# Will this change to a Trainium2 kernel pass its check?

The kernel runs 3 model parts in a row (gemma1b, dsv2, olmo1) on the 8 cores of one Trainium2 chip. It is written with Tile and Bass and kept as a source tree under src/, which a build step joins into one file. The check builds it, runs it in the instruction-level simulator with the race detector on, and compares the outputs with a reference. The source before the change passes.

## The change

~~~diff
--- a/src/gemma1b/turn_x.py
+++ b/src/gemma1b/turn_x.py
@@ -16,13 +16,16 @@
     e = ts(k.dve, out, src, gain, ALU.mult) if kt in SHARE else activate(k, out, src, ACT.Copy, scale=gain)
     k.banks.free[b] = e
     k.m.setdefault("xT", []).append(e)
+def _rest(n):
+    return range(4 * n, min(4 * n + 4, KT))
 def turn_rest(k, n, bank):
-    tiles_ = range(4 * n, min(4 * n + 4, KT))
     k.pe.wait(k.m["x"][2], k.banks.free[bank])
-    for kt in tiles_:
-        t = turn(k, k.banks.turn(bank, 128, 128, 128 * (kt - 4 * n)), k.sb["x_tok"][:, 2, bass.ds(kt, 128, step=KT)], k.c["ident"], mark=kt == tiles_[-1])
-    k.act.wait(t, k.m["g_a"])
-    for kt in tiles_:
+    for kt in _rest(n):
+        k.m["rest", n] = turn(k, k.banks.turn(bank, 128, 128, 128 * (kt - 4 * n)), k.sb["x_tok"][:, 2, bass.ds(kt, 128, step=KT)],
+                              k.c["ident"], mark=kt == _rest(n)[-1])
+def evict_rest(k, n, bank):
+    k.act.wait(k.m["rest", n], k.m["g_a"])
+    for kt in _rest(n):
         src, gain = k.banks.turn(bank, 128, 128, 128 * (kt - 4 * n)), k.g["g_a"][:, kt : kt + 1]
         e = activate(k, k.sb["xT"][:, kt, 256:384], src, ACT.Copy, scale=gain)
     k.banks.free[bank] = e
--- a/src/phases/attention.py
+++ b/src/phases/attention.py
@@ -13,9 +13,9 @@
     inputs.load_tables(k)
     act_tables.use(k, "exp")
     consts.fill(k)
+    inputs.load_own(k)
     inputs.pad(k)
     consts.load_gains(k)
-    inputs.load_own(k)
     consts.load_rotation(k)
     d_inputs.load_small(k)
     consts.load_tables(k)
@@ -27,9 +27,8 @@
     for k0 in (0, 3, 6):
         inputs.load_up(k, "w_gate", 0, k0, k0 + 3)
     inputs.load_x48(k)
-    for k0 in (0, 3, 6):
+    for k0 in (0, 3):
         inputs.load_up(k, "w_up", 0, k0, k0 + 3)
-    inputs.load_up(k, "w_gate", 1, 0, 9)
 def turn_and_project_keys(k):
     warm(k, 8, 5)
     consts.first_gain(k)
@@ -59,35 +58,43 @@
     qkv.project(k, "q", 0)
     qkv.scales(k, "q", 0)
     tables.build_queries(k, 1, 0)
+    turn_x.token_scales(k, 0, 2)
+    warm(k, 2, 6)
     qkv.turn_rotated(k, "k", 0, 0)
+    warm(k, 2, 6)
+    qkv.rotate(k, "q", 0, 0)
     qkv.turn_rotated(k, "k", 1, 1)
-    qkv.rotate(k, "q", 0, 0)
+    qkv.project(k, "v", 0)
+    qkv.values(k, 0)
     turn_x.token_squares(k, 2)
-    turn_x.token_scales(k, 0, 3)
+    qkv.turn_rotated(k, "q", 0, 0)
     turn_x.turn_rest(k, 0, 6)
-    qkv.project(k, "v", 0)
-    qkv.turn_rotated(k, "q", 0, 0)
-    qkv.values(k, 0)
     turn_x.turn_rest(k, 1, 4)
     attend.scores(k, 0, 2)
     attend.softmax(k, 0, 2)
     qkv.project(k, "v", 1)
-    turn_x.turn_rest(k, 2, 6)
     qkv.values(k, 1)
+    turn_x.evict_rest(k, 0, 6)
+    turn_x.evict_rest(k, 1, 4)
+    warm(k, 4, 3)
+    attend.turn_probs(k, 0, 5)
+    turn_x.turn_rest(k, 2, 3)
+    turn_x.evict_rest(k, 2, 3)
+    warm(k, 2, 2)
+    attend.mix(k, 0, 7)
     turn_x.token_ew(k, 2, 3)
-    qkv.project(k, "k", 2)
-    attend.turn_probs(k, 0, 5)
-    qkv.scales(k, "k", 2)
-    attend.mix(k, 0, 7)
-    qkv.project(k, "q", 1)
     out.partial(k, 0, ((0, 0, 3, False), (2, 3, 2, True), (3, 5, 2, False), (5, 7, 2, True)))
 def second_queries(k):
+    qkv.project(k, "k", 2)
+    qkv.scales(k, "k", 2)
+    turn_x.own_ew(k, 1, 7)
     qkv.rotate(k, "k", 2, 1)
-    turn_x.own_ew(k, 1, 7)
+    qkv.project(k, "q", 1)
     tables.build_queries(k, 1, 1)
     qkv.scales(k, "q", 1)
     qkv.rotate(k, "q", 1, 0)
     qkv.project(k, "v", 2)
+    turn_x.token_scales(k, 2, 3)
     qkv.turn_rotated(k, "k", 2, 1)
     qkv.values(k, 2)
     consts.turn_gains(k, 5)
@@ -108,8 +115,9 @@
     first_loads(k)
     turn_and_project_keys(k)
     first_queries(k)
-    inputs.load_up(k, "w_up", 1, 0, 9, k.m["w parts", 0].ready)
-    d_inputs.load_kv(k)
+    inputs.load_up(k, "w_up", 0, 6, 9, k.m["w parts", 0].ready)
+    for name in ("w_gate", "w_up"):
+        inputs.load_up(k, name, 1, 0, 9)
     second_queries(k)
     residual(k)
     act_tables.use(k, "gelu")
--- a/src/phases/mlp.py
+++ b/src/phases/mlp.py
@@ -4,7 +4,8 @@
 from src.gemma1b import attend, finish, inputs, mlp, out
 UP = ((0, 2), (1, 3))
 def stream_for_dsv2(k):
-    inputs.load_down(k, 0, 3, k.m["hT", 1].ready)
+    d_inputs.load_kv(k, k.m["hT", 0])
+    inputs.load_down(k, 0, 3)
     inputs.load_down(k, 3, 7)
     d_inputs.load_tiles(k, "w_q", 0, 16, [k.m["head scale", "q", 1], k.m["xo"]])
     d_inputs.load_tiles(k, "w_lift", 0, 4)
@@ -28,7 +29,7 @@
         up(g, j)
         for step in last_group(k, n):
             step()
-        for i in {2: (0,), 3: (1,), 4: (2, 3), 5: (4, 5), 6: (6,), 7: (7,), 8: (8,)}.get(n, ()):
+        for i in {7: (0, 1), 8: (2, 3), 9: (4,), 10: (5, 6), 11: (7,), 12: (8,)}.get(n, ()):
             fold.fold_tile(k, "wkv", i)
     act_tables.use(k, "exp")
     d_inputs.pad(k, [k.m["x1", 2], k.m["y_attn", 1]])
~~~

## Review

Nothing has been printed beyond the diff, which reorders loads, splits turn_rest into a PE part and an ACT part, and moves projections. This read asks what order of phases and loads src/phases/attention.py sets before the change.

~~~text
$ cat -n src/phases/attention.py | sed -n '1,80p'
1	from src.common import act_tables, consts
2	from src.common.warm import warm
3	from src.dsv2 import inputs as d_inputs
4	from src.gemma1b import attend, inputs, out, qkv, tables, turn_x
5	def first_loads(k):
6	    k.read_core_index()
7	    consts.load_ident(k)
8	    inputs.load_x(k, 0)
9	    consts.load_gain(k)
10	    inputs.load_x(k, 1)
11	    inputs.load_head_gains(k)
12	    inputs.load_keys(k)
13	    inputs.load_tables(k)
14	    act_tables.use(k, "exp")
15	    consts.fill(k)
16	    inputs.pad(k)
17	    consts.load_gains(k)
18	    inputs.load_own(k)
19	    consts.load_rotation(k)
20	    d_inputs.load_small(k)
21	    consts.load_tables(k)
22	    k.exchange.prime()
23	    inputs.load_qkv(k, "w_q", k.m["x"][1])
24	    inputs.load_qkv(k, "w_v")
25	    inputs.load_last_x(k)
26	    inputs.load_out(k)
27	    for k0 in (0, 3, 6):
28	        inputs.load_up(k, "w_gate", 0, k0, k0 + 3)
29	    inputs.load_x48(k)
30	    for k0 in (0, 3, 6):
31	        inputs.load_up(k, "w_up", 0, k0, k0 + 3)
32	    inputs.load_up(k, "w_gate", 1, 0, 9)
33	def turn_and_project_keys(k):
34	    warm(k, 8, 5)
35	    consts.first_gain(k)
36	    turn_x.pick(k)
37	    turn_x.token_squares(k, 0)
38	    for kt in range(9):
39	        turn_x.turn_tile(k, kt)
40	        if kt > 2:
41	            qkv.keys(k, kt - 3)
42	        if kt == 2:
43	            turn_x.token_squares(k, 1)
44	            warm(k, 4, 5)
45	        if kt == 4:
46	            tables.spread_gains(k, 1)
47	        if kt > 4:
48	            tables.build_keys(k, 1, kt - 5)
49	    for kt in range(6, 9):
50	        qkv.keys(k, kt)
51	def first_queries(k):
52	    turn_x.token_ew(k, 0, 2)
53	    turn_x.own_ew(k, 0, 7)
54	    warm(k, 4, 5)
55	    qkv.scales(k, "k", 0)
56	    qkv.rotate(k, "k", 0, 0)
57	    qkv.scales(k, "k", 1)
58	    qkv.rotate(k, "k", 1, 1)
59	    qkv.project(k, "q", 0)
60	    qkv.scales(k, "q", 0)
61	    tables.build_queries(k, 1, 0)
62	    qkv.turn_rotated(k, "k", 0, 0)
63	    qkv.turn_rotated(k, "k", 1, 1)
64	    qkv.rotate(k, "q", 0, 0)
65	    turn_x.token_squares(k, 2)
66	    turn_x.token_scales(k, 0, 3)
67	    turn_x.turn_rest(k, 0, 6)
68	    qkv.project(k, "v", 0)
69	    qkv.turn_rotated(k, "q", 0, 0)
70	    qkv.values(k, 0)
71	    turn_x.turn_rest(k, 1, 4)
72	    attend.scores(k, 0, 2)
73	    attend.softmax(k, 0, 2)
74	    qkv.project(k, "v", 1)
75	    turn_x.turn_rest(k, 2, 6)
76	    qkv.values(k, 1)
77	    turn_x.token_ew(k, 2, 3)
78	    qkv.project(k, "k", 2)
79	    attend.turn_probs(k, 0, 5)
80	    qkv.scales(k, "k", 2)
~~~

The lines gave the old order: turn_rest 0, 1, 2 used banks 6, 4, 6 and token_scales ran once for 0 to 3 after token_squares 2. This read asks how src/gemma1b/turn_x.py waits on and frees the banks, the ew tiles and the scales.

~~~text
$ cat -n src/gemma1b/turn_x.py | sed -n '1,80p'
1	import concourse.bass as bass
2	from src.common.kit import ACT, ALU, F32
3	from src.common.ops import activate, copy, mm, rsqrt, ts, turn
4	from src.gemma1b.config import EPS, KT, OWN
5	SHARE = (0, 2, 4, 6, 8)
6	TURN = (0, 7, 6)
7	def turn_tile(k, kt):
8	    b = TURN[kt % 3]
9	    k.pe.wait(k.m["ident"], k.banks.free[b])
10	    for i in range(2):
11	        k.pe.wait(k.m["x"][i])
12	        t = turn(k, k.banks.turn(b, 128, 128, 128 * i), k.sb["x_tok"][:, i, bass.ds(kt, 128, step=KT)], k.c["ident"], mark=i == 1)
13	    out, src, gain = k.sb["xT"][:, kt, 0:256], k.banks.turn(b, 128, 256), k.g["g_a"][:, kt : kt + 1]
14	    lane = k.dve if kt in SHARE else k.act
15	    lane.wait(t, k.m["g_a"])
16	    e = ts(k.dve, out, src, gain, ALU.mult) if kt in SHARE else activate(k, out, src, ACT.Copy, scale=gain)
17	    k.banks.free[b] = e
18	    k.m.setdefault("xT", []).append(e)
19	def turn_rest(k, n, bank):
20	    tiles_ = range(4 * n, min(4 * n + 4, KT))
21	    k.pe.wait(k.m["x"][2], k.banks.free[bank])
22	    for kt in tiles_:
23	        t = turn(k, k.banks.turn(bank, 128, 128, 128 * (kt - 4 * n)), k.sb["x_tok"][:, 2, bass.ds(kt, 128, step=KT)], k.c["ident"], mark=kt == tiles_[-1])
24	    k.act.wait(t, k.m["g_a"])
25	    for kt in tiles_:
26	        src, gain = k.banks.turn(bank, 128, 128, 128 * (kt - 4 * n)), k.g["g_a"][:, kt : kt + 1]
27	        e = activate(k, k.sb["xT"][:, kt, 256:384], src, ACT.Copy, scale=gain)
28	    k.banks.free[bank] = e
29	    k.m.setdefault("xT rest", []).append(e)
30	def pick(k):
31	    k.m["pick"] = copy(k.dve, k.sb.tiny("pick", [128, 64], F32)[:], k.c["ident"][:, bass.ds(k.dve_pid % 2, 64, step=2)])
32	def token_squares(k, i):
33	    sb = k.sb
34	    if i == 0:
35	        sb.tiny("x_ssq", [128, 3], F32)
36	    k.act.wait(k.m["x"][i])
37	    k.m["x_ssq", i] = activate(k, sb["junk"][:, i, :], sb["x_tok"][:, i, :], ACT.Square, accum=sb["x_ssq"][:, i : i + 1])
38	def token_ew(k, i0, i1):
39	    sb, c = k.sb, slice(i0, i1)
40	    if i0 == 0:
41	        for n in ("x_w", "x_r", "x_ew"):
42	            sb.tiny(n, [128, 3], F32)
43	    k.dve.wait([k.m["x_ssq", i] for i in range(i0, i1)])
44	    a = ts(k.dve, sb["x_w"][:, c], sb["x_ssq"][:, c], 1.0 / 1152, ALU.mult, EPS, ALU.add)
45	    k.dve.wait(a)
46	    b = ts(k.dve, sb["x_ew"][:, c], sb["x_w"][:, c], EPS, ALU.mult)
47	    for i in range(i0, i1):
48	        k.m["ew", i] = b
49	def token_scales(k, i0, i1):
50	    sb, r = k.sb, k.sb["x_r"][:, i0:i1]
51	    k.act.wait([k.m["x_ssq", i] for i in range(i0, i1)], k.m["eps"])
52	    e = rsqrt(k, r, r, sb["x_ssq"][:, i0:i1], 1.0 / 1152, sb["eps"][:])
53	    for i in range(i0, i1):
54	        k.m["r", i] = e
55	def own_ew(k, i, bank):
56	    sb, n = k.sb, 64 * (2 - i)
57	    if i == 0:
58	        sb.tiny("q_ew", [128, 2], F32)
59	    out = k.banks.acc(bank, n, 1)
60	    for part, j in enumerate((0, 1) if i == 0 else (2,)):
61	        k.pe.wait(k.m["ew", j], k.m["pick"], k.banks.free[bank])
62	        t = mm(k, out[64 * part : 64 * part + 64, :], sb["pick"][:], sb["x_ew"][:, j : j + 1], True, True, mark=True)
63	    k.dve.wait(t)
64	    k.m["q ew", i] = k.banks.free[bank] = copy(k.dve, sb["q_ew"][0:n, i : i + 1], out)
65	def own_x(k, bank):
66	    k.pe.wait(k.m["x48"], k.banks.free[bank])
67	    for kt in range(KT):
68	        t = turn(k, k.banks.turn(bank, 128, OWN, OWN * kt), k.sb["x48"][:, 128 * kt : 128 * kt + 128], k.c["ident"][0:48, 0:48], mark=kt == KT - 1)
69	    k.dve.wait(t)
70	    k.m["xo"] = k.banks.free[bank] = copy(k.dve, k.sb["xo"][:], k.banks.turn(bank, 128, 432).rearrange("p (k t) -> p k t", k=KT))
~~~

The read showed turn_rest taking free[bank] on PE and only the eviction renewing it, so after the split banks 6 and 4 keep an old free entry until evict_rest. This read asks which banks and waits qkv.project, values, rotate and turn_rotated use in between.

~~~text
$ cat -n src/gemma1b/qkv.py | sed -n '1,80p'
1	import concourse.bass as bass
2	from src.common.kit import ACT, ALU, F32
3	from src.common.ops import activate, copy, mm, rsqrt, stt, tt, turn
4	from src.gemma1b.config import KT
5	BANK = {("k", 0): 2, ("k", 1): 3, ("k", 2): 4, ("q", 0): 5, ("q", 1): 6, ("v", 0): 7, ("v", 1): 0, ("v", 2): 1}
6	def _mm(k, what, i, kt):
7	    w, n = k.sb[f"w_{what}"][:, kt, :], _rows(what, i)
8	    if what == "q":
9	        x = k.sb["xT"][:, kt, bass.ds(k.pe_parity + 256 * i, n, step=2)]
10	    else:
11	        x = k.sb["xT"][:, kt, 128 * i : 128 * i + 128]
12	    return mm(k, k.banks.acc(BANK[what, i], n, 256), x, w, kt == 0, kt == KT - 1, mark=kt == KT - 1)
13	def keys(k, kt):
14	    k.pe.wait(k.m["xT"][kt], k.m["w_k"], [k.banks.free[BANK["k", i]] for i in range(2)])
15	    for i in range(2):
16	        k.m["proj", "k", i] = _mm(k, "k", i, kt)
17	def project(k, what, i):
18	    late = i == 2 or (what, i) == ("q", 1)
19	    k.pe.wait(k.m["xT rest" if late else "xT"], k.m[f"w_{what}"], k.banks.free[BANK[what, i]])
20	    for kt in range(KT):
21	        k.m["proj", what, i] = _mm(k, what, i, kt)
22	def values(k, i):
23	    bank = BANK["v", i]
24	    k.act.wait(k.m["proj", "v", i], k.m["r", i])
25	    e = activate(k, k.sb["v"][:, i, :], k.banks.acc(bank, 128, 256), ACT.Copy, scale=k.sb["x_r"][:, i : i + 1])
26	    k.banks.free[bank] = e
27	    k.m.setdefault("v", []).append(e)
28	def _rows(what, i):
29	    return 64 if (what, i) == ("q", 1) else 128
30	def _scale(k, what, i):
31	    n, at = _rows(what, i), i + 3 * (what == "q")
32	    return k.sb["h_ssq"][0:n, at : at + 1], k.sb["h_rr"][0:n, at : at + 1]
33	def scales(k, what, i):
34	    sb, n = k.sb, _rows(what, i)
35	    if "h_ssq" not in sb.tensors:
36	        sb.tiny("h_ssq", [128, 5], F32), sb.tiny("h_rr", [128, 5], F32)
37	    src, (ssq, rr) = k.banks.acc(BANK[what, i], n, 256), _scale(k, what, i)
38	    k.act.wait(k.m["proj", what, i], k.m.get("junk"))
39	    a = k.m["junk"] = activate(k, sb["junk"][0:n, 0, 0:256], src, ACT.Square, accum=ssq)
40	    ew, ew_ready = (sb["x_ew"], k.m["ew", i]) if what == "k" else (sb["q_ew"], k.m["q ew", i])
41	    k.act.wait(a, ew_ready)
42	    k.m["head scale", what, i] = rsqrt(k, rr, rr, ssq, 1.0 / 256, ew[0:n, i : i + 1])
43	def rotate(k, what, i, slot):
44	    sb, dve, pool, n = k.sb, k.dve, k.pool, _rows(what, i)
45	    src, (_, rr) = k.banks.acc(BANK[what, i], n, 256), _scale(k, what, i)
46	    dve.wait(k.m["head scale", what, i], k.m["table", what] if what == "k" else k.m["table", what, i], k.m.get(("t free", slot)))
47	    c, s = "c" + what, "s" + what
48	    t1, t2, kr = sb["t1"][0:n, slot, :], sb["t2"][0:n, slot, :], sb["kr"][0:n, slot, :]
49	    stt(dve, t1, src, rr, sb[c][0:n, i, :], ALU.mult, ALU.mult)
50	    a = stt(dve, t2, src, rr, sb[s][0:n, i, :], ALU.mult, ALU.mult)
51	    k.banks.free[BANK[what, i]] = a
52	    pool.wait(a, k.m.get(("kr free", slot)))
53	    tt(pool, kr[:, 0:128], t1[:, 0:128], t2[:, 128:256], ALU.subtract)
54	    k.m["t free", slot] = k.m["kr", what, i] = tt(pool, kr[:, 128:256], t1[:, 128:256], t2[:, 0:128], ALU.add)
55	def turn_rotated(k, what, i, slot):
56	    sb, n, bank = k.sb, _rows(what, i), BANK[what, i]
57	    k.pe.wait(k.m["kr", what, i], k.banks.free[bank])
58	    for half in (0, 1):
59	        t = turn(k, k.banks.turn(bank, 128, n, n * half), sb["kr"][0:n, slot, 128 * half : 128 * half + 128], k.c["ident"][0:n, 0:n], mark=half == 1)
60	    k.m["kr free", slot] = t
61	    k.dve.wait(t)
62	    e = copy(k.dve, sb[f"{what}T"][:, :, 128 * i : 128 * i + n], k.banks.turn(bank, 128, 2 * n).rearrange("p (h t) -> p h t", h=2))
63	    k.banks.free[bank] = e
64	    k.m.setdefault(f"{what}T", []).append(e)
~~~

The lines showed project, values, rotate and turn_rotated each taking a bank from the BANK table of line 5; project and turn_rotated wait on its free entry, while values, rotate and turn_rotated renew it; v 0 uses 7, v 1 uses 0. In the diff, the old order ran project q 1 before out.partial while the new one runs it after own_ew 1. This read asks which banks out.partial and the later steps take, and how "w parts" is set.

~~~text
$ cat -n src/gemma1b/out.py | sed -n '1,80p'
1	from src.common.kit import ALU, F32
2	from src.common.norms import over_tiles, over_tokens, pooled_end, pooled_start, squares, token_scale
3	from src.common.ops import act_copy, copy, mm, tt
4	from src.gemma1b.attend import ROWS
5	from src.gemma1b.config import D, EACH, KT, OWN
6	def partial(k, a, places):
7	    sb, n, src = k.sb, ROWS[a], k.sb[f"w_src{a}"]
8	    k.pe.wait(k.m["mixT", a], k.m["w_o"])
9	    parts = []
10	    for bank, m0, count, on_act in places:
11	        k.pe.wait(k.banks.free[bank])
12	        for m in range(m0, m0 + count):
13	            for half in (0, 1):
14	                t = mm(k, k.banks.acc(bank, 128, n, n * (m - m0)), sb["w_o"][:, half, 128 * m : 128 * m + 128], sb["mixT"][:, half, 128 * a : 128 * a + n],
15	                       half == 0, half == 1, mark=half == 1)
16	        lane = k.act if on_act else k.dve
17	        lane.wait(t)
18	        out = src[:, :, m0 : m0 + count, :].rearrange("p s m t -> p m s t")
19	        y = k.banks.acc(bank, 128, n * count).rearrange("p (m s t) -> p m s t", m=count, s=8)
20	        e = k.banks.free[bank] = act_copy(k, out, y) if on_act else copy(k.dve, out, y)
21	        parts.append(e)
22	    flat = lambda name: sb[f"{name}{a}"][:].rearrange("p s m t -> p s (m t)")
23	    k.m["w parts", a] = k.exchange.scatter(flat("w_dst"), flat("w_src"), "R p S f -> S p R f", after=parts)
24	def over_heads(k, a, bank):
25	    k.pe.wait(k.m["w parts", a], k.banks.free[bank])
26	    n = KT * ROWS[a] // 8
27	    for r in (0, 1):
28	        for h in range(4):
29	            src = k.sb[f"w_dst{a}"][:, 2 * h + r].rearrange("p m t -> p (m t)")
30	            t = mm(k, k.banks.acc(bank, 128, n, n * r), k.c["ident"], src, h == 0, h == 3, mark=h == 3)
31	    k.m["y_attn", a] = t
32	def own(g):
33	    return slice(EACH * g, EACH * g + EACH)
34	def norm_room(k, g):
35	    return k.sb["nsq"][:, :, own(g)], k.sb["yg"][:, :, own(g)]
36	def norm_start(k, g, y, ready, gain):
37	    sq, yg = norm_room(k, g)
38	    a = k.m["norm sq", g] = squares(k, y, ready, sq)
39	    k.dve.wait(a, k.m["gains"])
40	    k.m["norm gained", g] = tt(k.dve, yg, y, over_tokens(gain, EACH), ALU.mult)
41	    return k.m["norm gained", g]
42	def norm_end(k, g, bank):
43	    (sq, yg), scale = norm_room(k, g), k.sb["n_scale"][:, own(g)]
44	    c = token_scale(k, sq, k.m["norm sq", g], scale, D, bank)
45	    k.dve.wait(k.m["norm gained", g], c)
46	    return tt(k.dve, yg, yg, over_tiles(scale, KT), ALU.mult)
47	def _natural(x, count):
48	    return x.rearrange("p k (g t r) -> p g k t r", g=count, r=2)
49	def _gain_first(k, a, y_bank):
50	    sb, first, count = k.sb, 2 * a, 2 - a
51	    cols = slice(EACH * first, EACH * (first + count))
52	    y = k.banks.acc(y_bank, 128, 2 * KT * 8 * count).rearrange("p (r k g t) -> p g k t r", r=2, k=KT, g=count)
53	    sq = [squares(k, y[:, i], k.m["y_attn", a], _natural(sb["nsq"][:, :, cols], count)[:, i]) for i in range(count)]
54	    gain = k.g["g_a2"].unsqueeze(2).unsqueeze(3).to_broadcast([128, KT, EACH // 2, 2])
55	    k.dve.wait(sq, k.m["gains"])
56	    for i in range(count):
57	        out = _natural(sb["yg"][:, :, cols], count)[:, i]
58	        k.m["norm gained", first + i] = k.banks.free[y_bank] = tt(k.dve, out, y[:, i], gain, ALU.mult)
59	    return sq, cols
60	def first_norm(k, y_bank, bank):
61	    sq, cols = _gain_first(k, 0, y_bank)
62	    scale = k.sb.tiny("n_scale", [128, OWN], F32)[:, cols]
63	    k.m["scale1"] = token_scale(k, k.sb["nsq"][:, :, cols], sq, scale, D, bank)
64	def second_start(k, g, scale=None, ready=None):
65	    sb, t, (_, yg) = k.sb, own(g), norm_room(k, g)
66	    k.dve.wait(k.m["norm gained", g], ready or k.m["scale1"])
67	    a = tt(k.dve, yg, yg, over_tiles(sb["n_scale"][:, t] if scale is None else scale, KT), ALU.mult)
68	    k.dve.wait(a, k.m["xo"])
69	    b = k.m["x1", g] = tt(k.dve, sb["x1"][:, :, t], yg, sb["xo"][:, :, t], ALU.add)
70	    k.dve.wait(b)
71	    k.m["x1 gained", g] = tt(k.dve, yg, sb["x1"][:, :, t], over_tokens(k.g["g_m"], EACH), ALU.mult)
72	    return a
73	def second_squares(k, g):
74	    k.m["x1 sq", g] = squares(k, k.sb["x1"][:, :, own(g)], k.m["x1", g], norm_room(k, g)[0])
75	def _send(k, g, scale, ready):
76	    k.dve.wait(k.m["x1 gained", g], ready)
77	    a = tt(k.dve, k.sb[f"h_src{g}"][:], norm_room(k, g)[1], over_tiles(scale, KT), ALU.mult)
78	    before = [k.m["hT", 0]] if g == 1 else []
79	    k.m["hT", g] = k.exchange.gather(k.sb[f"hT{g}"][:], k.sb[f"h_src{g}"][:], "R p k t -> S p R k t", after=[a, *before])
80	    return a
~~~

The diff shows that load_up w_up 1 carried an explicit wait on "w parts" 0 .ready and was followed by load_kv. This read asks which queue, tile and waits load_up, load_own, load_down and the pads use.

~~~text
$ cat -n src/gemma1b/inputs.py | sed -n '1,80p'
1	import numpy as np
2	import concourse.bass as bass
3	from src.common.consts import NEVER, Batch, inline
4	from src.common.stream import tiles
5	from src.gemma1b.config import FF, GROUPS, HIDDEN, KT, PAD, PARTS, WINDOW
6	def masks():
7	    out = []
8	    for p in (0, 1):
9	        gap = np.arange(p, 384, 2)[:, None] - np.arange(384)[None, :]
10	        out.append(np.where((gap >= 0) & (gap < WINDOW), 0.0, NEVER))
11	    return np.stack(out, axis=1)
12	def load_x(k, *tiles_):
13	    x = k.ins["gemma1b_x"].rearrange("(i p) d -> p i d", p=128)
14	    for i in tiles_:
15	        batch = Batch(k, k.act, f"x{i}")
16	        batch.load(k.sb["x_tok"][:, i, :], x[:, i, :])
17	        k.m.setdefault("x", []).append(batch.mark())
18	def load_last_x(k):
19	    k.m["x"].append(k.stream.load(k.sb["x_tok"][:, 2, :], k.ins["gemma1b_x"][256:384, :]))
20	def _by_row(k, name):
21	    return k.sb[name][:], k.ins[f"gemma1b_{name}"].rearrange("(p k) c -> p k c", k=KT)
22	def load_keys(k):
23	    batch = Batch(k, k.act, "w_k")
24	    batch.load(*_by_row(k, "w_k"))
25	    k.m["w_k"] = batch.mark()
26	def load_qkv(k, name, after=()):
27	    k.m[name] = k.stream.load(*_by_row(k, name), after)
28	def load_tables(k):
29	    batch = Batch(k, k.act, "cos")
30	    for name in ("cos", "sin"):
31	        batch.load(k.sb[name][:], k.ins[f"gemma1b_{name}"].rearrange("(i p) d -> p i d", p=128))
32	    k.m["cos"] = batch.mark()
33	def load_x48(k):
34	    x, x48 = k.ins["gemma1b_x"], k.sb["x48"]
35	    k.m["x48"] = [k.stream.load(x48[16 * g : 16 * g + 16, :], x[bass.ds(k.sp_pid * 16 + 128 * g, 16), :]) for g in range(GROUPS)]
36	def load_out(k):
37	    k.m["w_o"] = k.stream.load(k.sb["w_o"][:], tiles(k.ins["gemma1b_w_o"], 0, 2))
38	def load_up(k, name, part, k0, k1, after=()):
39	    c0, c1 = PARTS[part]
40	    out = k.sb[name][:, FF * k0 : FF * k1].rearrange("p (k c) -> p k c", c=FF)[:, :, c0:c1]
41	    k.m.setdefault((name, part), []).append(k.stream.load(out, tiles(k.ins[f"gemma1b_{name}"], k0, k1)[:, :, c0:c1], after))
42	def load_down(k, k0, k1, after=()):
43	    down, n, full = k.ins["gemma1b_w_down"], HIDDEN[-1][1], min(k1, 6)
44	    if k0 < full:
45	        k.m.setdefault("w_down", []).append(k.stream.load(k.sb["w_down"][:, k0:full, :], tiles(down, k0, full), after))
46	    if k1 == 7:
47	        k.m.setdefault("w_down", []).append(k.stream.load(k.sb["w_down"][0:n, 6, :], down[768:864, :], after))
48	def pad(k):
49	    for name in ("w_gate", "w_up"):
50	        k.m["pad"] = k.pool.done(k.nc.gpsimd.memset(k.sb[name][:, KT * FF : KT * FF + PAD], 0.0))
51	def load_head_gains(k):
52	    batch = Batch(k, k.act, "gemma_gains")
53	    for i, name in enumerate(("g_kn", "g_qn")):
54	        batch.load(k.sb["head_gains"][0:1, 256 * i : 256 * i + 256], k.ins[f"gemma1b_{name}"].rearrange("(a c) -> a c", a=1))
55	    k.m["g_n"] = batch.mark()
56	def load_own(k):
57	    sb, c = k.sb, Batch(k, k.pool, "gemma_own")
58	    own, mask = bass.ds(k.pool_pid % 2, 1), inline(k, "gemma_mask", masks())
59	    for name in ("cos", "sin"):
60	        src, t = k.ins[f"gemma1b_{name}"].rearrange("(i two) d -> i two d", two=2), sb[f"{name}_q"]
61	        c.load(t[:, 0:1, :], src[0:128, own, :])
62	        c.load(t[0:64, 1:2, :], src[128:192, own, :])
63	    c.load(sb["mask"][:, 0:1, 0:256], mask[0:128, own, 0:256])
64	    c.load(sb["mask"][0:64, 1:2, :], mask[128:192, own, :])
65	    k.m["own"] = c.mark()
~~~

The lines did not show where load_kv places its tiles. This read asks which memory, queue and waits the dsv2 input loads of src/dsv2/inputs.py use, load_kv and load_tiles first of all.

~~~text
$ cat -n src/dsv2/inputs.py | sed -n '1,80p'
1	import concourse.bass as bass
2	from src.common.consts import Batch
3	from src.common.kit import BF
4	from src.common.stream import tiles
5	from src.dsv2.config import FF, HIDDEN, PAD
6	def load_small(k):
7	    batch = Batch(k, k.pool, "dsv2_small")
8	    for name in ("cos", "sin"):
9	        batch.load(k.sb.tiny(f"d_{name}", [128, 2, 32], BF)[:], k.ins[f"dsv2_{name}"].rearrange("(i p) c -> p i c", p=128))
10	    k.m["dsv2_small"] = batch.mark()
11	def load_kv(k, after=()):
12	    kv, raw = tiles(k.ins["dsv2_w_kv"], 0, 16), k.sb["d_wkv_raw"]
13	    k.m["d_wkv_raw"] = [k.stream.load(raw[:, :, 0:128], kv[:, :, bass.ds((k.sp_pid // 2) * 128, 128)], after),
14	                        k.stream.load(raw[:, :, 128:192], kv[:, :, 512:576])]
15	def load_tiles(k, name, k0, k1, after=()):
16	    out = {"w_q": "d_wq_raw", "w_lift": "d_lift", "w_o": "d_wo"}[name]
17	    k.m.setdefault(("loaded", out), []).append(k.stream.load(k.sb[out][:, k0:k1, :], tiles(k.ins[f"dsv2_{name}"], k0, k1), after))
18	def load_up(k, name, k0, k1, after):
19	    out = k.sb[f"d_{name}"][:, FF * k0 : FF * k1].rearrange("p (k c) -> p k c", c=FF)
20	    k.m.setdefault(f"d_{name}", []).append(k.stream.load(out, tiles(k.ins[f"dsv2_w_{name}"], k0, k1), after))
21	def pad(k, after):
22	    k.pool.wait(after)
23	    for name in ("d_gate", "d_up"):
24	        k.m["d_pad"] = k.pool.done(k.nc.gpsimd.memset(k.sb[name][:, 16 * FF : 16 * FF + PAD], 0.0))
25	def zero_down(k):
26	    for rows in (slice(32, 64), slice(64, 128)):
27	        k.pool.wait(k.pool.last)
28	        k.m["d_down zeros"] = k.pool.done(k.nc.gpsimd.memset(k.sb["d_down"][rows, 5, :], 0.0))
29	def load_down(k, hidden, after):
30	    for j in hidden:
31	        rows = 128 if j < 5 else HIDDEN[5][1]
32	        src = k.ins["dsv2_w_down"][128 * j : 128 * j + rows, :]
33	        k.m.setdefault("d_down", []).append(k.stream.load(k.sb["d_down"][0:rows, j, :], src, [after, k.m["folded"], k.m["d_down zeros"]]))
~~~

The diff moves load_kv into stream_for_dsv2 and delays fold_tile from n = 2 to n = 7. This read asks what order src/phases/mlp.py sets around these steps and what the down loads wait on.

~~~text
$ cat -n src/phases/mlp.py | sed -n '1,70p'
1	from src.common import act_tables
2	from src.dsv2 import fold
3	from src.dsv2 import inputs as d_inputs
4	from src.gemma1b import attend, finish, inputs, mlp, out
5	UP = ((0, 2), (1, 3))
6	def stream_for_dsv2(k):
7	    inputs.load_down(k, 0, 3, k.m["hT", 1].ready)
8	    inputs.load_down(k, 3, 7)
9	    d_inputs.load_tiles(k, "w_q", 0, 16, [k.m["head scale", "q", 1], k.m["xo"]])
10	    d_inputs.load_tiles(k, "w_lift", 0, 4)
11	    d_inputs.load_tiles(k, "w_o", 0, 16)
12	def gemma1b_down(k, g, banks=(0, 1, 2)):
13	    for c in range(3):
14	        mlp.down_part(k, g, c, banks[c], c == 1)
15	def last_group(k, n):
16	    return {
17	        0: [lambda: attend.turn_probs(k, 1, 4), lambda: attend.mix(k, 1, 5)],
18	        1: [lambda: out.partial(k, 1, ((6, 0, 5, False), (7, 5, 4, True))), lambda: fold.turn_tables(k, 4)],
19	        9: [lambda: out.late_residual(k, 0, 4, 5)],
20	        11: [lambda: out.late_residual(k, 1, 4, 5)],
21	        12: [lambda: out.late_residual(k, 2, 4, 5)],
22	        13: [lambda: out.late_residual(k, 3, 4, 5)],
23	    }.get(n, [])
24	def gemma1b_mlp(k):
25	    up = lambda g, j: mlp.up_tile(k, g, j, UP[j % 2])
26	    late = lambda j: mlp.late_tile(k, 2, j, UP[j % 2])
27	    for n, (g, j) in enumerate([(g, j) for js in (range(4), range(4, 7)) for g in (0, 1) for j in js]):
28	        up(g, j)
29	        for step in last_group(k, n):
30	            step()
31	        for i in {2: (0,), 3: (1,), 4: (2, 3), 5: (4, 5), 6: (6,), 7: (7,), 8: (8,)}.get(n, ()):
32	            fold.fold_tile(k, "wkv", i)
33	    act_tables.use(k, "exp")
34	    d_inputs.pad(k, [k.m["x1", 2], k.m["y_attn", 1]])
35	    for n, bank in enumerate((4, 5, 6, 7, 4, 5)):
36	        mlp.down_part(k, n // 3, n % 3, bank, n % 3 == 1)
37	        if n > 2:
38	            fold.fold_tile(k, "wq", n - 3)
39	    d_inputs.zero_down(k)
40	    fold.fold_lift(k)
41	    late(0)
42	    finish.start(k, 0, 7)
43	    fold.fold_tile(k, "wq", 3)
44	    late(1)
45	    finish.end(k, 0, 4)
46	    fold.fold_tile(k, "wq", 4)
47	    late(2)
48	    finish.send(k, 0, 5)
49	    fold.fold_tile(k, "wq", 5)
50	    late(3)
51	    finish.start(k, 1, 6)
52	    fold.fold_tile(k, "wq", 6)
53	    late(4)
54	    finish.end(k, 1, 7)
55	    fold.fold_tile(k, "wq", 7)
56	    fold.fold_tile(k, "wq", 8)
57	    late(5)
58	    finish.send(k, 1, 4)
59	    late(6)
60	    act_tables.use(k, "gelu")
61	    mlp.late_act(k, 2)
62	    act_tables.use(k, "exp")
~~~

The lines of mlp.py and inputs.py showed that load_down once waited on hT 1 .ready, while the change gives load_kv the bare object hT 0. The layout is still open. This grep asks where d_wkv_raw, w_down, x_tok and own tables are placed in memory and who names .ready.

~~~text
$ grep -rnE 'd_wkv_raw|w_down\b|x_tok|"cos_q"|cos_q|\.ready|"junk"|w_src|w_dst|"hT"|hT0|d_wkv\b' src
src/main.py:10:        "gemma1b_w_q": (None, HEADS), "gemma1b_w_o": (HEADS, None), "gemma1b_w_gate": (None, ALL), "gemma1b_w_up": (None, ALL), "gemma1b_w_down": (ALL, None),
src/main.py:12:        "dsv2_w_gate": (None, ALL), "dsv2_w_up": (None, ALL), "dsv2_w_down": (ALL, None),
src/gemma1b/inputs.py:16:        batch.load(k.sb["x_tok"][:, i, :], x[:, i, :])
src/gemma1b/inputs.py:19:    k.m["x"].append(k.stream.load(k.sb["x_tok"][:, 2, :], k.ins["gemma1b_x"][256:384, :]))
src/gemma1b/inputs.py:43:    down, n, full = k.ins["gemma1b_w_down"], HIDDEN[-1][1], min(k1, 6)
src/gemma1b/inputs.py:45:        k.m.setdefault("w_down", []).append(k.stream.load(k.sb["w_down"][:, k0:full, :], tiles(down, k0, full), after))
src/gemma1b/inputs.py:47:        k.m.setdefault("w_down", []).append(k.stream.load(k.sb["w_down"][0:n, 6, :], down[768:864, :], after))
src/gemma1b/tables.py:20:    k.m["table", "q", i] = _build(k, bank, 256, ("cq", "sq"), ("cos_q", "sin_q"), slice(0, (128, 64)[i]), slice(i, i + 1), range(4))
src/gemma1b/mlp.py:7:        pe.wait(k.m["hT", g], k.m[w, int(j > 3)], k.m["pad"], k.banks.free[bank])
src/gemma1b/mlp.py:20:        k.pe.wait(k.m["hT", g], k.banks.free[bank])
src/gemma1b/mlp.py:42:    pe.wait(k.m["w_down"], k.banks.free[bank])
src/gemma1b/mlp.py:46:            t = mm(k, k.banks.acc(bank, 128, 128, 128 * (m - 3 * c)), sb["w_down"][0:size, j, 128 * m : 128 * m + 128], sb[f"hid{g}"][0:size, j, :],
src/gemma1b/turn_x.py:12:        t = turn(k, k.banks.turn(b, 128, 128, 128 * i), k.sb["x_tok"][:, i, bass.ds(kt, 128, step=KT)], k.c["ident"], mark=i == 1)
src/gemma1b/turn_x.py:23:        t = turn(k, k.banks.turn(bank, 128, 128, 128 * (kt - 4 * n)), k.sb["x_tok"][:, 2, bass.ds(kt, 128, step=KT)], k.c["ident"], mark=kt == tiles_[-1])
src/gemma1b/turn_x.py:37:    k.m["x_ssq", i] = activate(k, sb["junk"][:, i, :], sb["x_tok"][:, i, :], ACT.Square, accum=sb["x_ssq"][:, i : i + 1])
src/gemma1b/plan.py:6:    row("A", 0, ("x_tok", [128, 3, 1152], BF), ("xT", [128, 9, 384], BF), ("w_k", [128, 9, 256], BF), ("w_v", [128, 9, 256], BF),
src/gemma1b/plan.py:9:    row("B", 0, ("w_gate", [128, KT * FF + PAD], BF), ("w_up", [128, KT * FF + PAD], BF), ("w_down", [128, 7, 1152], BF))
src/gemma1b/plan.py:10:    row("C", 22656, ("junk", [128, 3, 1152], BF), ("x48", [48, 1152], BF))
src/gemma1b/plan.py:16:    at = row("D", at, ("mixT", [128, 2, 192], BF), ("cos_q", [128, 2, 128], BF), ("sin_q", [128, 2, 128], BF))
src/gemma1b/qkv.py:38:    k.act.wait(k.m["proj", what, i], k.m.get("junk"))
src/gemma1b/qkv.py:39:    a = k.m["junk"] = activate(k, sb["junk"][0:n, 0, 0:256], src, ACT.Square, accum=ssq)
src/gemma1b/out.py:7:    sb, n, src = k.sb, ROWS[a], k.sb[f"w_src{a}"]
src/gemma1b/out.py:23:    k.m["w parts", a] = k.exchange.scatter(flat("w_dst"), flat("w_src"), "R p S f -> S p R f", after=parts)
src/gemma1b/out.py:29:            src = k.sb[f"w_dst{a}"][:, 2 * h + r].rearrange("p m t -> p (m t)")
src/gemma1b/out.py:78:    before = [k.m["hT", 0]] if g == 1 else []
src/gemma1b/out.py:79:    k.m["hT", g] = k.exchange.gather(k.sb[f"hT{g}"][:], k.sb[f"h_src{g}"][:], "R p k t -> S p R k t", after=[a, *before])
src/phases/mlp.py:7:    inputs.load_down(k, 0, 3, k.m["hT", 1].ready)
src/phases/attention.py:111:    inputs.load_up(k, "w_up", 1, 0, 9, k.m["w parts", 0].ready)
src/phases/dsv2.py:23:        inputs.load_up(k, "gate", 0, 4, [k.m["y", 0].ready, k.m["x1", 2], k.m["y_attn", 1]])
src/phases/dsv2.py:25:            inputs.load_up(k, "gate", k0, k0 + 4, k.m["y", 1].ready)
src/common/exchange.py:16:        mark.ready = after
src/dsv2/inputs.py:12:    kv, raw = tiles(k.ins["dsv2_w_kv"], 0, 16), k.sb["d_wkv_raw"]
src/dsv2/inputs.py:13:    k.m["d_wkv_raw"] = [k.stream.load(raw[:, :, 0:128], kv[:, :, bass.ds((k.sp_pid // 2) * 128, 128)], after),
src/dsv2/inputs.py:32:        src = k.ins["dsv2_w_down"][128 * j : 128 * j + rows, :]
src/dsv2/project.py:11:    k.pe.wait(k.m["yr", g], k.m["d_wkv"], k.banks.free[bank])
src/dsv2/project.py:13:        mm(k, out[:, 0:64], sb["d_wkv"][:, kt, 0:128], y[:, bass.ds(k.pe_parity * 4, 4), kt, :], kt == 0, kt == YT - 1)
src/dsv2/project.py:15:        t = mm(k, out[:, 64:192], sb["d_wkv"][:, kt, 64:192], y[:, :, kt, :], kt == 0, kt == YT - 1, mark=kt == YT - 1)
src/dsv2/plan.py:5:    row("C", 0, ("d_wq", [128, 9, 384], BF), ("d_wkv", [128, 9, 192], BF), ("d_lift", [128, 4, 512], BF), ("d_wo", [128, 16, 256], BF),
src/dsv2/plan.py:7:    at = row("C", 24704, ("d_wq_raw", [128, 16, 384], BF), ("d_wkv_raw", [128, 16, 192], BF))
~~~

The grep placed x_tok in zone A, w_gate and w_down in zone B, junk and x48 in zone C from 22656, d_wkv_raw in zone C behind d_wq_raw from 24704, and showed that src/common/exchange.py line 16 gives a mark its .ready from an argument after. This read asks what the mark itself stands for when load_kv waits on hT 0 without .ready.

~~~text
$ cat -n src/common/exchange.py | sed -n '1,60p'
1	from concourse import mybir
2	from src.common.lanes import Mark
3	F32 = mybir.dt.float32
4	class Exchange:
5	    def __init__(self, k):
6	        self.k, self.sends = k, 0
7	        self.all_read = []
8	    def _send(self, after, out, in_, **word):
9	        pool = self.k.pool
10	        pool.wait(after)
11	        n, self.sends = self.sends, self.sends + 1
12	        arrived, read = self.k.tc.alloc_semaphore(f"arrived{n}"), self.k.tc.alloc_semaphore(f"read{n}")
13	        trigger = pool.eng.remote_dma_broadcast_einops(out, in_, remote_sem=arrived, local_sem=read, **word)
14	        mark = Mark(arrived, trigger.ins.remote_sem_inc())
15	        mark.read = Mark(read, pool.eng.remote_dma_broadcast_local_sem_inc)
16	        mark.ready = after
17	        self.all_read.append(mark.read)
18	        return mark
19	    def prime(self):
20	        sb = self.k.sb
21	        if "prime_src" not in sb.tensors:
22	            self.k.m["prime_src"] = self.k.pool.done(self.k.nc.gpsimd.memset(sb.tiny("prime_src", [128, 2], F32)[:], 0.0))
23	        landing = sb.tiny(f"prime{self.sends}", [128, 8, 2], F32)
24	        self.all_read.append(self.gather(landing[:], sb["prime_src"][:], "R p c -> S p R c", after=[self.k.m["prime_src"]]))
25	    def gather(self, out, in_, word, after=()):
26	        return self._send(after, out, in_, repeat=word)
27	    def scatter(self, out, in_, word, after=()):
28	        return self._send(after, out, in_, rearrange=word)
~~~

A bare exchange mark means arrival. This read asks how a load in src/common/stream.py picks its semaphore.

~~~text
$ cat -n src/common/stream.py | sed -n '1,40p'
1	from src.common.lanes import Mark
2	def tiles(dram, k0, k1, p=128):
3	    return dram[p * k0 : p * k1, :].rearrange("(k p) c -> p k c", p=p)
4	class Stream:
5	    def __init__(self, k, depth=16):
6	        self.k, self.depth, self.count = k, depth, 0
7	        self.ring = [k.tc.alloc_semaphore(f"stream{i}") for i in range(depth)]
8	    def load(self, out, in_, after=()):
9	        sp = self.k.sp
10	        sp.wait(after)
11	        turn, slot = divmod(self.count, self.depth)
12	        self.count += 1
13	        if turn:
14	            sp.wait(Mark(self.ring[slot], 16 * turn))
15	        sp.eng.dma_start(out=out, in_=in_).then_inc(self.ring[slot], 16)
16	        return Mark(self.ring[slot], 16 * (turn + 1))
~~~

Stream waits for the ring slot. The change adds calls of warm, from src/common/warm.py, on banks 6, 6, 3 and 2. This read asks whether it waits on free of its bank and whether it renews that entry.

~~~text
$ cat -n src/common/warm.py | sed -n '1,30p'
1	from src.common.ops import mm
2	def warm(k, n, bank):
3	    k.pe.wait(k.m["ones"], k.banks.free[bank])
4	    ones = k.sb["ones"][:]
5	    for _ in range(n):
6	        t = mm(k, k.banks.acc(bank, 128, 512), ones, ones.unsqueeze(1).to_broadcast([128, 4, 128]), True, True, mark=_ == n - 1)
7	    k.banks.free[bank] = t
~~~

warm waits on free and renews it. Open hazards: d_wkv_raw load against its fold, banks 6 and 4 until evict_rest. This grep asks where stream_for_dsv2 is called and who reads folded.

~~~text
$ grep -rnE 'stream_for_dsv2|gemma1b_attention|gemma1b_mlp|"folded"|clear|free_semaphore|barrier|all_read|xT rest|"r", |x_r"|"x_ssq|h_ssq|token_scales|PARTS|turn_rest' src
src/olmo1/project.py:29:def token_scales(k, bank):
src/gemma1b/config.py:9:PARTS = ((0, 512), (512, FF))
src/gemma1b/inputs.py:5:from src.gemma1b.config import FF, GROUPS, HIDDEN, KT, PAD, PARTS, WINDOW
src/gemma1b/inputs.py:39:    c0, c1 = PARTS[part]
src/gemma1b/turn_x.py:19:def turn_rest(k, n, bank):
src/gemma1b/turn_x.py:29:    k.m.setdefault("xT rest", []).append(e)
src/gemma1b/turn_x.py:35:        sb.tiny("x_ssq", [128, 3], F32)
src/gemma1b/turn_x.py:37:    k.m["x_ssq", i] = activate(k, sb["junk"][:, i, :], sb["x_tok"][:, i, :], ACT.Square, accum=sb["x_ssq"][:, i : i + 1])
src/gemma1b/turn_x.py:41:        for n in ("x_w", "x_r", "x_ew"):
src/gemma1b/turn_x.py:43:    k.dve.wait([k.m["x_ssq", i] for i in range(i0, i1)])
src/gemma1b/turn_x.py:44:    a = ts(k.dve, sb["x_w"][:, c], sb["x_ssq"][:, c], 1.0 / 1152, ALU.mult, EPS, ALU.add)
src/gemma1b/turn_x.py:49:def token_scales(k, i0, i1):
src/gemma1b/turn_x.py:50:    sb, r = k.sb, k.sb["x_r"][:, i0:i1]
src/gemma1b/turn_x.py:51:    k.act.wait([k.m["x_ssq", i] for i in range(i0, i1)], k.m["eps"])
src/gemma1b/turn_x.py:52:    e = rsqrt(k, r, r, sb["x_ssq"][:, i0:i1], 1.0 / 1152, sb["eps"][:])
src/gemma1b/turn_x.py:54:        k.m["r", i] = e
src/gemma1b/qkv.py:19:    k.pe.wait(k.m["xT rest" if late else "xT"], k.m[f"w_{what}"], k.banks.free[BANK[what, i]])
src/gemma1b/qkv.py:24:    k.act.wait(k.m["proj", "v", i], k.m["r", i])
src/gemma1b/qkv.py:25:    e = activate(k, k.sb["v"][:, i, :], k.banks.acc(bank, 128, 256), ACT.Copy, scale=k.sb["x_r"][:, i : i + 1])
src/gemma1b/qkv.py:32:    return k.sb["h_ssq"][0:n, at : at + 1], k.sb["h_rr"][0:n, at : at + 1]
src/gemma1b/qkv.py:35:    if "h_ssq" not in sb.tensors:
src/gemma1b/qkv.py:36:        sb.tiny("h_ssq", [128, 5], F32), sb.tiny("h_rr", [128, 5], F32)
src/phases/last.py:54:    project.token_scales(k, 4)
src/phases/last.py:86:    k.pool.wait(k.exchange.all_read)
src/phases/mlp.py:6:def stream_for_dsv2(k):
src/phases/mlp.py:24:def gemma1b_mlp(k):
src/phases/attention.py:66:    turn_x.token_scales(k, 0, 3)
src/phases/attention.py:67:    turn_x.turn_rest(k, 0, 6)
src/phases/attention.py:71:    turn_x.turn_rest(k, 1, 4)
src/phases/attention.py:75:    turn_x.turn_rest(k, 2, 6)
src/phases/attention.py:107:def gemma1b_attention(k):
src/schedule.py:3:    attention.gemma1b_attention(k)
src/schedule.py:4:    mlp.stream_for_dsv2(k)
src/schedule.py:5:    mlp.gemma1b_mlp(k)
src/schedule.py:12:    k.pool.wait(k.exchange.all_read)
src/common/exchange.py:7:        self.all_read = []
src/common/exchange.py:17:        self.all_read.append(mark.read)
src/common/exchange.py:24:        self.all_read.append(self.gather(landing[:], sb["prime_src"][:], "R p c -> S p R c", after=[self.k.m["prime_src"]]))
src/dsv2/inputs.py:33:        k.m.setdefault("d_down", []).append(k.stream.load(k.sb["d_down"][0:rows, j, :], src, [after, k.m["folded"], k.m["d_down zeros"]]))
src/dsv2/fold.py:13:    dve.wait(k.m.get(f"d_{what}_raw"), k.m.get(("loaded", f"d_{what}_raw")), k.m["gains"], k.m.get("folded"))
(42 lines in all)
~~~

The schedule grep gave gemma1b_attention, stream_for_dsv2 and gemma1b_mlp in that order, and fold_tile waits on d_wkv_raw, gains and folded. What does the check on the changed kernel return?

## Verdict

1. The change splits turn_rest into PE turns and ACT evictions, adds warm calls, moves projections, scales, loads and folds.
2. Banks 6 and 4 keep old free entries until evict_rest; the steps between use banks 2 and 0 (the diff, qkv.py 5), and k 2 and q 1 follow the evictions: closed. Bank 3 is freed before out.partial; warm waits on free and renews it (warm.py 3, 7): closed.
3. kr slot 0: q 0 rotates after the turn of k 0 set "kr free" (qkv.py 52, 60): closed.
4. x_r: columns 0 and 1, later column 2, each before its values and waited on (qkv.py 24; turn_x.py 51): closed.
5. w_up 0's last part is appended (gemma1b/inputs.py 41) before up_tile builds its wait (gemma1b/mlp.py 7); the parts it waits for need w_o (out.py 8), queued earlier (attention.py 26): closed.
6. load_kv waits for arrival of hT 0 (exchange.py 14); schedule.py 3-5 builds that first, and out.py 76-79 names no load: no cycle. d_wkv_raw starts at 24704 + 16*384*2 = 36992, past x48's end at 22656 + 6912 + 2304 = 31872: closed.
7. Folds 0 to 8 still run once each, behind d_wkv_raw and "folded" (fold.py 13), after turn_tables (phases/mlp.py 18): closed.
8. The SP queue blocked behind hT 0 (stream.py 10) weighs most; it delays w_down and d_wq_raw but likely blocks nothing that hT 0 needs.

Forecast: passes.

## The check

~~~text
tile_stack_gemma1b_dsv2_olmo1.py: 47 modules, 1840 lines
Relative error of output 0 in the simulator: 5.175e-03
Relative error of output 1 in the simulator: 6.809e-03
Relative error of output 2 in the simulator: 7.753e-03
1 passed
~~~

## What the pass rests on

The check returned a pass with relative errors 5.175e-03, 6.809e-03 and 7.753e-03. Bank 3's handover between evict_rest 2 and out.partial looks decisive. This grep asks where the library raises RaceCondition.

~~~text
$ grep -rnE 'RaceCondition|[Rr]ace detect|vector clock|happens.before' lib/concourse
(library or docs, not printed)
~~~

The docs may say how PSUM accesses of two engines are checked. This grep asks which docs pages speak of races and PSUM banks.

~~~text
$ grep -rnE '[Rr]ace|PSUM.*(order|wait|sync)' docs
(library or docs, not printed)
~~~

The grep pointed to lib/concourse/race_detector.pyi, where SemaphoreRace and PsumBankConflict are among the subclasses of RaceCondition. This read asks what PsumBankConflict covers, since bank 3 lies in PSUM.

~~~text
$ cat -n lib/concourse/race_detector.pyi | sed -n '1,75p'
(library or docs, not printed)
~~~

This grep asks whether the line that renews the free entry in src/gemma1b/turn_x.py occurs once, and in what form the changed file holds it.

~~~text
$ grep -rnE 'banks\.free|rest' src/gemma1b/turn_x.py
9:    k.pe.wait(k.m["ident"], k.banks.free[b])
17:    k.banks.free[b] = e
19:def _rest(n):
21:def turn_rest(k, n, bank):
22:    k.pe.wait(k.m["x"][2], k.banks.free[bank])
23:    for kt in _rest(n):
24:        k.m["rest", n] = turn(k, k.banks.turn(bank, 128, 128, 128 * (kt - 4 * n)), k.sb["x_tok"][:, 2, bass.ds(kt, 128, step=KT)],
25:                              k.c["ident"], mark=kt == _rest(n)[-1])
26:def evict_rest(k, n, bank):
27:    k.act.wait(k.m["rest", n], k.m["g_a"])
28:    for kt in _rest(n):
31:    k.banks.free[bank] = e
32:    k.m.setdefault("xT rest", []).append(e)
64:        k.pe.wait(k.m["ew", j], k.m["pick"], k.banks.free[bank])
67:    k.m["q ew", i] = k.banks.free[bank] = copy(k.dve, sb["q_ew"][0:n, i : i + 1], out)
69:    k.pe.wait(k.m["x48"], k.banks.free[bank])
73:    k.m["xo"] = k.banks.free[bank] = copy(k.dve, k.sb["xo"][:], k.banks.turn(bank, 128, 432).rearrange("p (k t) -> p k t", k=KT))
~~~

The stub gives, as one case of PsumBankConflict (a kind of RaceCondition), unordered accesses of two engines to the same 32-partition quadrant of a PSUM bank, and line 31 holds the one renewal of free in evict_rest. What does the check report when that renewal is taken away, so that bank 3 goes unguarded to out.partial?

Line 31 of turn_x.py hands banks 6, 4 and 3 from the ACT evictions to the next PE writer. Banks 4 and 6 stay ordered without it, because project of k 2 and q 1 waits for "xT rest" (qkv.py 19). Bank 3 does not: out.partial waits for mixT 0, w_o and free[3], which would be the mark of warm on PE. The matmuls of out.partial into bank 3 would then have no order behind the ACT copy of tile 8, and the race detector should report a data race on bank 3 between PE and ACT.

~~~diff
--- a/src/gemma1b/turn_x.py
+++ b/src/gemma1b/turn_x.py
@@ -28,7 +28,6 @@
     for kt in _rest(n):
         src, gain = k.banks.turn(bank, 128, 128, 128 * (kt - 4 * n)), k.g["g_a"][:, kt : kt + 1]
         e = activate(k, k.sb["xT"][:, kt, 256:384], src, ACT.Copy, scale=gain)
-    k.banks.free[bank] = e
     k.m.setdefault("xT rest", []).append(e)
 def pick(k):
     k.m["pick"] = copy(k.dve, k.sb.tiny("pick", [128, 64], F32)[:], k.c["ident"][:, bass.ds(k.dve_pid % 2, 64, step=2)])
~~~

Data race: the race detector should stop the run with a RaceCondition, likely PsumBankConflict, on bank 3 between the ACT read in evict_rest 2 and the PE matmuls of out.partial 0.

~~~text
tile_stack_gemma1b_dsv2_olmo1.py: 47 modules, 1839 lines
E   concourse.bass_interp.WorkerRaceCondition: Worker process crashed during simulation: 1 (exit code 1), 2 (exit code 1), 3 (exit code 1), 4 (exit code 1), 5 (exit code 1), 6 (exit code 1), 7 (exit code 1), 8 (exit code 1)
E   Worker 1 raised bass_rust.PsumBankConflict: PSUM bank conflict (core 0): PE WRITE(bank3) and the earlier Activation READ(bank3) both use PSUM bank 3, partitions 0-31, and nothing orders them: the earlier instruction is Activation instruction #39 and engine PE is only synchronized with Activation instructions through #30. Two engines may not access one 2048-byte PSUM bank within the same 32-partition quadrant at the same time, reads included and whether or not their bytes overlap (here partitions 0-127 on Activation and 0-127 on PE): the bank is one single-ported RAM per partition and the hardware does not arbitrate. On trn2 the NEFF runs to completion and NRT reports TRAINIUM_NC_ERROR_TYPE_PSUM_COLLISION (NRT_EXEC_COMPLETED_WITH_ERR, code 1004), a colliding read can return corrupted data and a colliding Activation or DVE write is mostly dropped; measured for every pairing of a PE write, an Activation read or write and a DVE read or write in one block, clean across quadrants and across banks. Order the two with a semaphore wait, or put them on different banks. (neuron-cc's schedul
E   Prior Instruction I-592 : ACT Activation wait:S[lane_pe]>=31 out=[dt.bfloat16@timed_kernel/xT_95_set+3328:[[3456, 128], [1, 128]]] in=[dt.bfloat16@bank3_set:[[1024, 128], [1, 128]], 0, dt.float32@timed_kernel/g_a_320_set+8:[[9, 128], [1, 1]], 0] func=ActivationFunctionType.Copy  update:S[lane_act]++1 layer=timed_kernel
E   Current Instruction I-625 :  PE Matmult out=[dt.float32@bank3_set:[[512, 128], [1, 128]]] in=[dt.bfloat16@timed_kernel/mixT_126_set:[[384, 128], [1, 128]], dt.bfloat16@timed_kernel/w_o_99_set+640:[[2304, 128], [1, 128]]] start_tensor_calc=True stop_tensor_calc=False tile_size=(128, 128) tile_position=(0, 0)  layer=timed_kernel
E   Prior READ AP: PhysicalAccessPattern(ap=[[1024, 128], [1, 128]], offset=0, dtype=dt.bfloat16, dynamic_ap_info=None, memref='bank3', memsetref='bank3_set', shape_register=None, bass_ap=None)
E   Current WRITE AP: PhysicalAccessPattern(ap=[[512, 128], [1, 128]], offset=0, dtype=dt.float32, dynamic_ap_info=None, memref='bank3', memsetref='bank3_set', shape_register=None, bass_ap=None)
E   Prior Instruction Traceback:
E     File "test_sim_stack_gemma1b_dsv2_olmo1.py", line 1161, in test_tile_stack_gemma1b_dsv2_olmo1
E       _rtest()
E     File "test_sim_stack_gemma1b_dsv2_olmo1.py", line 867, in test_tile_stack_gemma1b_dsv2_olmo1
E       _ret = tile_stack_gemma1b_dsv2_olmo1_kernel(tc, ins, outs)
E     File "src/main.py:26, in tile_stack_gemma1b_dsv2_olmo1_kernel
E       schedule__run(k)
E     File "src/schedule.py:3, in schedule__run
E       phases_attention__gemma1b_attention(k)
E     File "src/phases/attention.py:117, in phases_attention__gemma1b_attention
E       phases_attention__first_queries(k)
E     File "src/phases/attention.py:82, in phases_attention__first_queries
E       gemma1b_turn_x__evict_rest(k, 2, 3)
E     File "src/gemma1b/turn_x.py:30, in gemma1b_turn_x__evict_rest
E       e = common_ops__activate(k, k.sb["xT"][:, kt, 256:384], src, common_kit__ACT.Copy, scale=gain)
E     File "src/common/ops.py:10, in common_ops__activate
E       return k.act.done(k.nc.scalar.activation(out, in_, func, scale=scale, accum_out=accum, **kw))
E   Current Instruction Traceback:
E     File "test_sim_stack_gemma1b_dsv2_olmo1.py", line 1161, in test_tile_stack_gemma1b_dsv2_olmo1
E       _rtest()
E     File "test_sim_stack_gemma1b_dsv2_olmo1.py", line 867, in test_tile_stack_gemma1b_dsv2_olmo1
E       _ret = tile_stack_gemma1b_dsv2_olmo1_kernel(tc, ins, outs)
E     File "src/main.py:26, in tile_stack_gemma1b_dsv2_olmo1_kernel
E       schedule__run(k)
E     File "src/schedule.py:3, in schedule__run
E       phases_attention__gemma1b_attention(k)
E     File "src/phases/attention.py:117, in phases_attention__gemma1b_attention
E       phases_attention__first_queries(k)
E     File "src/phases/attention.py:86, in phases_attention__first_queries
E       gemma1b_out__partial(k, 0, ((0, 0, 3, False), (2, 3, 2, True), (3, 5, 2, False), (5, 7, 2, True)))
E     File "src/gemma1b/out.py:14, in gemma1b_out__partial
E       t = common_ops__mm(k, k.banks.acc(bank, 128, n, n * (m - m0)), sb["w_o"][:, half, 128 * m : 128 * m + 128], sb["mixT"][:, half, 128 * a : 128 * a + n],
E     File "src/common/ops.py:3, in common_ops__mm
E       inst = k.nc.tensor.matmul(out, lhsT=lhsT, rhs=rhs, start=start, stop=stop)
E   (The other workers' errors are in this exception's `raised`, and on stderr.)
1 failed
~~~

## Why

In the changed kernel, `evict_rest` in src/gemma1b/turn_x.py stores the mark of its last ACT copy in `k.banks.free[bank]`, and `out.partial` waits for `free[3]` before its matmuls into bank 3. Without that store the run failed with PsumBankConflict: nothing ordered the PE write of `out.partial` behind the ACT read of `evict_rest(k, 2, 3)`, Activation instruction #39, PE being synchronized only through #30. This bears out the bank 3 handover. The patch also dropped the entries for banks 6 and 4; no run tests these apart, nor the moved loads, the `load_kv` wait on `hT` 0, the later folds or the other reordered steps. To carry away: in the versions that passed, the eviction of each `turn_rest` bank renewed its `free` entry, and the version without that renewal failed at bank 3.

Read before the verdict: src/phases/attention.py:1-80, src/gemma1b/turn_x.py:1-80, src/gemma1b/qkv.py:1-80, src/gemma1b/out.py:1-80, src/gemma1b/inputs.py:1-80, src/dsv2/inputs.py:1-80, src/phases/mlp.py:1-70, src/common/exchange.py:1-60, src/common/stream.py:1-40, src/common/warm.py:1-30.
